# Will this change to a Trainium2 kernel pass its check?

The kernel runs 3 model parts in a row (tinyllama, hgrn, minicpm2) on the 8 cores of one Trainium2 chip. It is written with Tile and Bass and kept as a source tree under src/, which a build step joins into one file. The check builds it, runs it in the instruction-level simulator with the race detector on, and compares the outputs with a reference. The source before the change passes.

## The change

~~~diff
--- a/src/minicpm2/ffn.py
+++ b/src/minicpm2/ffn.py
@@ -16,7 +16,7 @@
     return [
         Load(w_down, strips(w_down[:, 0 : HID_TILES - 1, :], rows(src[0:full, :]), 3) + strips(w_down[SKIP:P, HID_TILES - 1, :], src[full:HID, :], 3)),
     ]
-def run(kit):
+def run(kit, meanwhile):
     nc = kit.nc
     gate, up = kit.kept.pop("m_w_gu")
     x1 = kit.kept["m_x1"]
@@ -40,6 +40,7 @@
     nc.scalar.activation(act[:], both[:, 0], ACT.Silu)
     nc.vector.tensor_mul(hid[:], act[:], both[:, 1])
     down(kit, kit.kept.pop("m_w_down"), hid)
+    meanwhile()
 def down(kit, w_down, hid):
     nc = kit.nc
     last, got = kit.take("m_last"), kit.boxes.next(0, B, KT)
--- a/src/schedule.py
+++ b/src/schedule.py
@@ -38,8 +38,7 @@
         with tc.manual_schedule(engines={PE, POOL}):
             first_loads(kit)
             first_layer(kit)
-            second_layer(kit)
-            third_layer(kit)
+            third_layer(kit, second_layer(kit))
 def first_loads(kit):
     push = kit.stream.push
     push(t_embed.loads(kit))
@@ -97,25 +96,20 @@
     t_ffn.close(kit, 1)
     h_enter.send(kit, 1)
     h_enter.send_sums(kit, 1)
-    h_oproj.run(kit, 0)
     push(m_ffn.loads(kit) + m_qkv.loads(kit) + m_oproj.loads(kit), after=project(kit, 1))
-    behind = h_ffn.gate_up(kit, 0)
-    behind.held = True
-    up = behind.steps()
-    steps.run(up[:2])
-    h_oproj.run(kit, 1)
-    behind.held = False
-    behind.send()
-    steps.run(up[2:])
-    ahead = h_ffn.gate_up(kit, 1)
-    up = ahead.steps()
+    for c in range(COUNT):
+        h_oproj.run(kit, c)
+    behind, ahead = (h_ffn.gate_up(kit, c) for c in range(COUNT))
+    steps.run(behind.steps()[:2])
     m_setup.blanks(kit)
-    steps.run(up)
-    with kit.tc.issue_after(ahead.made.ins):
+    steps.run(ahead.steps())
+    steps.run(behind.steps()[2:])
+    with kit.tc.issue_after(behind.made.ins):
         m_qkv.double(kit)
-    for c in range(COUNT):
-        steps.run(h_ffn.down(kit, c).steps())
+    rest = h_ffn.down(kit, 0).steps()
+    steps.run(h_ffn.down(kit, 1).steps())
     m_qkv.enter(kit)
+    return rest
 def project(kit, c):
     groups = h_project.steps(kit, c)
     first = groups[0]()
@@ -123,16 +117,15 @@
     steps.run(groups[1:])
     h_oproj.send(kit, c, after=kept)
     return first
-def third_layer(kit):
+def third_layer(kit, rest):
     done = Outputs(kit)
-    toks = [done.turn(c, kit.kept["h_y"][c]) for c in range(COUNT)]
     outputs.store_kept(kit, 0, kit.outs[0])
     kit.stream.push(m_cache.value_loads(kit) + m_ffn.down_loads(kit), after=m_qkv.run(kit))
     m_attention.scores(kit)
     m_attention.mix(kit)
-    mark = m_oproj.run(kit, meanwhile=lambda: outputs.store_kept(kit, 1, kit.outs[0]))
+    mark = m_oproj.run(kit, meanwhile=lambda: steps.run(rest))
     for c in range(COUNT):
-        done.store(c, toks[c], kit.outs[1], after=mark)
-    m_ffn.run(kit)
+        done.store(c, done.turn(c, kit.kept["h_y"][c]), kit.outs[1], after=mark)
+    m_ffn.run(kit, meanwhile=lambda: outputs.store_kept(kit, 1, kit.outs[0]))
     m_close.run(kit)
 
~~~

## Review

In src/schedule.py, the down steps of chunk 0 move into m_oproj.run and done.turn moves after it. Which calls stand around second_layer and third_layer in src/schedule.py, and in which order, before the change?

~~~text
$ cat -n src/schedule.py | sed -n '1,80p'
1	from src.common import boxes, consts, outputs, steps, workspace
2	from src.common.arena import Arena
3	from src.common.banks import Banks
4	from src.common.chunks import COUNT
5	from src.common.evac import Evac
6	from src.common.exchange import Line
7	from src.common.kit import Kit
8	from src.common.outputs import Outputs
9	from src.common.stream import Stream
10	from src.common.types import PE, POOL
11	from src.hgrn import enter as h_enter
12	from src.hgrn import ffn as h_ffn
13	from src.hgrn import oproj as h_oproj
14	from src.hgrn import plan as h_plan
15	from src.hgrn import project as h_project
16	from src.hgrn import vectors as h_vectors
17	from src.minicpm2 import attention as m_attention
18	from src.minicpm2 import cache as m_cache
19	from src.minicpm2 import close as m_close
20	from src.minicpm2 import ffn as m_ffn
21	from src.minicpm2 import oproj as m_oproj
22	from src.minicpm2 import plan as m_plan
23	from src.minicpm2 import qkv as m_qkv
24	from src.minicpm2 import setup as m_setup
25	from src.tinyllama import attention as t_attention
26	from src.tinyllama import embed as t_embed
27	from src.tinyllama import ffn as t_ffn
28	from src.tinyllama import oproj as t_oproj
29	from src.tinyllama import plan as t_plan
30	from src.tinyllama import qkv as t_qkv
31	from src.tinyllama import vectors as t_vectors
32	def run(tc, ins, outs):
33	    plan = [*consts.PLAN, *workspace.PLAN, *boxes.PLAN, *outputs.PLAN, *t_plan.PLAN, *h_plan.PLAN, *m_plan.PLAN]
34	    with tc.sbuf_pool(name="arena", bufs=1) as sbuf, tc.psum_pool(name="banks", bufs=1) as psum:
35	        arena = Arena(sbuf, plan)
36	        mail = boxes.Boxes(arena)
37	        kit = Kit(tc, tc.nc, ins, outs, arena, Banks(psum), Stream(tc), mail, Line(tc, mail.all()))
38	        with tc.manual_schedule(engines={PE, POOL}):
39	            first_loads(kit)
40	            first_layer(kit)
41	            second_layer(kit)
42	            third_layer(kit)
43	def first_loads(kit):
44	    push = kit.stream.push
45	    push(t_embed.loads(kit))
46	    kit.start()
47	    push(t_embed.small_loads(kit) + t_qkv.loads(kit))
48	    kit.find_core()
49	    push(t_oproj.loads(kit))
50	def vectors(kit):
51	    t_vectors.add(kit)
52	    h_vectors.add(kit)
53	    m_setup.vectors(kit)
54	    return kit.vectors.loads()
55	def first_layer(kit):
56	    push = kit.stream.push
57	    t_qkv.double_key(kit)
58	    t_embed.run(kit)
59	    t_qkv.run(kit)
60	    loads = t_ffn.loads(kit)
61	    push(vectors(kit) + m_cache.key_loads(kit) + loads[:4])
62	    t_attention.start(kit)
63	    t_attention.scores(kit, 2)
64	    t_attention.scores(kit, 1)
65	    t_attention.mix(kit, 2)
66	    t_attention.scores(kit, 0)
67	    t_attention.mix(kit, 1)
68	    t_oproj.send(kit, 1)
69	    t_attention.mix(kit, 0)
70	    t_oproj.send(kit, 0)
71	    kit.vectors.finish()
72	    h_project.biases(kit)
73	    m_setup.matrices(kit)
74	    evac = Evac(kit.nc)
75	    m_cache.turn_keys(kit, evac, range(0, 6))
76	    for c in range(COUNT):
77	        t_oproj.run(kit, c)
78	    m_cache.turn_keys(kit, evac, range(6, 12))
79	    wave = t_ffn.gate_up(kit, 0).wave_steps(4)
80	    mark = wave[0]()
~~~

Lines 38-42 put all layers under manual_schedule for PE and POOL, in source order; the printed part ends at line 80 in first_layer, so second_layer was not shown except in the diff's hunks. The diff moves h_ffn.gate_up and h_ffn.down, imported at line 12 from src/hgrn/ffn.py. What do gate_up and down touch there?

~~~text
$ cat -n src/hgrn/ffn.py | sed -n '1,80p'
1	from src.common import glu, norms
2	from src.common.stream import Load
3	from src.common.types import CORES, P
4	from src.common.weights import Weights, rows, zipped
5	from src.hgrn.config import D, HID_TILES, KT, OWN, OWNERS
6	def loads(kit):
7	    kit.kept["h_w_gu"] = pair = [Weights(kit, f"h_w_{name}", KT, 1) for name in ("gate", "up")]
8	    return zipped(*[w.loads((0, rows(kit.ins[f"hgrn_w_m{name}"]))) for w, name in zip(pair, ("gate", "up"))])
9	def down_loads(kit):
10	    tile = kit.take("h_w_down.0")
11	    kit.kept["h_w_down"] = Weights(kit, "h_w_down", CORES * len(HID_TILES), 1, [tile])
12	    return [Load(tile, ((tile[:], rows(kit.ins["hgrn_w_mdown"][:, kit.own_clipped(OWN, D)])),))]
13	def gate_up(kit, c):
14	    gx_all, ss_all = kit.kept["h_feed"][c]
15	    rstd, hid = kit.take(f"h_rstd{c}"), kit.take(f"h_hid{c}")
16	    factors = norms.Factors(kit, ss_all[0:OWNERS], f"h_rstd_col{c}", rstd, D)
17	    feed = [(k, gx_all[:, k // 2, k % 2, :]) for k in range(KT)]
18	    return glu.GateUp(kit, feed, kit.kept["h_w_gu"], HID_TILES, factors, hid, box(kit, c))
19	def box(kit, c):
20	    return kit.boxes.hidden(c)
21	def down(kit, c):
22	    y = kit.take(f"h_y{c}")
23	    kit.kept.setdefault("h_y", []).append(y)
24	    return glu.Down(kit, box(kit, c), kit.kept["h_w_down"], HID_TILES, kit.kept["h_x1"][c][:], y[:])
~~~

Lines 18-24 show gate_up and down built from glu.GateUp and glu.Down, with y appended to h_y in call order, and the box taken from kit.boxes.hidden; held and made were not shown. Which steps, sends and banks does src/common/glu.py, imported at line 1, give GateUp and Down?

~~~text
$ cat -n src/common/glu.py | sed -n '30,109p'
30	        for i, ps in enumerate(self.banks):
31	            now = self.halves(i, ps)
32	            late and late()
33	            late = now
34	        late()
35	    def tile(self, i):
36	        nc, lo, t = self.kit.nc, self.tiles[i], self.hid.shape[-1]
37	        if i == 0:
38	            self.factors.sums()
39	        ps = self.kit.bank("acc", [P, 2, t])
40	        for half, w in enumerate(self.weights):
41	            done = accumulate(nc, ps[:, half, :], [(w.at(k, lo, P), x) for k, x in self.feed])
42	        if i == 0:
43	            self.factors.spread()
44	        self.halves(i, ps)()
45	        return done
46	    def send(self):
47	        while self.waiting:
48	            i = self.waiting.pop(0)
49	            self.kit.line.gather(self.box[:, :, i : i + 2, :], self.hid[:, i : i + 2, :])
50	    def halves(self, i, ps):
51	        nc, t = self.kit.nc, self.hid.shape[-1]
52	        both, act = self.kit.glu_work(t)
53	        nc.vector.tensor_mul(both[:], ps[:], self.factors.out[:].unsqueeze(1).to_broadcast([P, 2, t]))
54	        nc.scalar.activation(act[:], both[:, 0, :], ACT.Silu)
55	        def join():
56	            self.made = nc.vector.tensor_mul(self.hid[:, i, :], act[:], both[:, 1, :])
57	            if self.box is not None and i % 2:
58	                self.waiting.append(i - 1)
59	                self.held or self.send()
60	        return join
61	def parts(kit, name, hid, w_down, part):
62	    tiles = range(hid.shape[1])
63	    def group(s):
64	        cols = [(2 * s + j) * P for j in range(2)]
65	        return [(lambda bank, j=j: bank[:, j, :], [(w_down.at(i, col, P), hid[:, i, :]) for i in tiles]) for j, col in enumerate(cols)]
66	    groups = [(group(s), part[:, s]) for s in range(part.shape[1])]
67	    kit.pipeline.run(name, groups, [P, 2, hid.shape[-1]], [hid, *w_down.tiles], kit.boxes.hid)
68	def close(kit, got, x1, out):
69	    nc = kit.nc
70	    ps = kit.bank("tr", list(x1.shape))
71	    for r in range(got.shape[1]):
72	        nc.tensor.matmul(ps[:].rearrange("p j t -> p (j t)"), kit.consts.ident[:], got[:, r].rearrange("p j t -> p (j t)"), start=r == 0, stop=r == got.shape[1] - 1)
73	    return nc.vector.tensor_add(out, ps[:], x1)
74	class Down:
75	    def __init__(self, kit, box, w_down, tiles, x1, out):
76	        self.kit, self.box, self.w, self.tiles, self.x1, self.out = kit, box, w_down, tiles, x1, out
77	        self.arrived = {}
78	    def steps(self):
79	        pairs = range(0, len(self.tiles), 2)
80	        return [*[lambda i=i: self.pair(i) for i in pairs], self.leave]
81	    def pair(self, first):
82	        nc, t, last = self.kit.nc, self.out.shape[-1], len(self.tiles)
83	        if first == 0:
84	            self.ps = self.kit.bank("acc", [P, 2, t])
85	        for r in range(self.box.shape[1]):
86	            for i in range(first, min(first + 2, last)):
87	                for j in range(2):
88	                    begin, end = first == r == i == j == 0, r == self.box.shape[1] - 1 and i == last - 1
89	                    lhsT = self.w.at(r * last + i, j * P, P)
90	                    done = nc.tensor.matmul(self.ps[:, j, :], lhsT, self.box[:, r, i, :], start=begin, stop=end, skip_group_check=True)
91	                    self.arrived.setdefault(first // 2, done)
92	    def leave(self):
93	        self.kit.nc.vector.tensor_add(self.out, self.ps[:], self.x1)
~~~

Lines 78-93 show Down.steps as matmuls into one acc bank from the box and then leave, a vector add of ps and x1; line 46-49 gathers the hidden halves by kit.line.gather. The box is kit.boxes.hidden(c). In src/common/boxes.py, named by import boxes at line 1 of src/schedule.py, where are boxes placed, and who shares one?

~~~text
$ cat -n src/common/boxes.py | sed -n '1,70p'
1	from src.common.arena import Buf, each
2	from src.common.chunks import BLOCK, COUNT, STARTS, T, TOKENS, WIDTHS
3	from src.common.types import BF16, CORES, P
4	HID_TILES = 4
5	PLAN = [
6	    *[b for i in range(2) for b in each(f"box{i}", (P, CORES, 2, T), BF16, "start", "end")],
7	    *[b for i in range(2) for b in each(f"row_box{i}", (CORES, 2, T), BF16, "start", "end")],
8	    Buf("hid_box", (P, CORES * HID_TILES * TOKENS), BF16, "start", "end"),
9	]
10	class Boxes:
11	    def __init__(self, arena):
12	        self.wide = [[arena.take(f"box{i}{c}") for i in range(2)] for c in range(COUNT)]
13	        self.rows = [[arena.take(f"row_box{i}{c}") for i in range(2)] for c in range(COUNT)]
14	        self.hid = arena.take("hid_box")
15	        self.turn, self.row_turn = [0] * COUNT, [0] * COUNT
16	    def all(self):
17	        pairs = [box for kind in (self.wide, self.rows) for pair in kind for box in pair]
18	        return [box[:] for box in (*pairs, self.hid)]
19	    def next(self, c, width=None, parts=2):
20	        box = self.wide[c][self.turn[c] % 2]
21	        self.turn[c] += 1
22	        width = width or WIDTHS[c]
23	        flat = box[:].rearrange("p r j t -> p (r j t)")
24	        return flat[:, 0 : CORES * parts * width].rearrange("p (r j t) -> p r j t", r=CORES, j=parts)
25	    def next_row(self, c):
26	        box = self.rows[c][self.row_turn[c] % 2]
27	        self.row_turn[c] += 1
28	        return box[:]
29	    def outputs(self):
30	        n = CORES * 2 * P
31	        flat = [self.hid[0:BLOCK, i * n : (i + 1) * n] for i in range(self.hid.shape[1] // n)]
32	        return [x.rearrange("p (r f) -> p r f", r=CORES) for x in flat]
33	    def spare(self, c):
34	        n = CORES * 2
35	        return self.hid[:, n * STARTS[c] : n * (STARTS[c] + WIDTHS[c])].rearrange("p (r j t) -> p r j t", r=CORES, j=2)
36	    def hidden(self, c):
37	        n = CORES * HID_TILES
38	        return self.hid[:, n * STARTS[c] : n * (STARTS[c] + WIDTHS[c])].rearrange("p (r i t) -> p r i t", r=CORES, i=HID_TILES)
~~~

Lines 29-38 answer it: outputs(), spare(c) and hidden(c) are all views of the one hid_box, so they share its bytes. Hazard one is chunk 0's late read of hidden(0) against another view's writes. In src/common/outputs.py, imported at line 8 of src/schedule.py, which views do turn, store and store_kept use, and when?

~~~text
$ cat -n src/common/outputs.py | sed -n '1,70p'
1	from src.common.arena import Buf, each
2	from src.common.chunks import BLOCK, BLOCKS, H, STARTS, T
3	from src.common.types import BF16, CORES, P
4	PLAN = [
5	    *each("y_tok", (BLOCK, H, 2 * P), BF16, "h_ffn1", "m_close"),
6	    *each("y_keep", (P, CORES, 2, T), BF16, "h_project", "m_ffn"),
7	    Buf("y_all", (BLOCK, max(BLOCKS), CORES * 2 * P), BF16, "h_close", "m_close"),
8	]
9	def keep(kit, c, y_all):
10	    tile = kit.kept[f"y_keep{c}"] = kit.take(f"y_keep{c}")
11	    return kit.nc.scalar.copy(tile[:], y_all)
12	def store_kept(kit, c, out):
13	    nc, y, tok = kit.nc, kit.kept.pop(f"y_keep{c}"), kit.arena.again("y_all")
14	    for i in range(BLOCKS[c]):
15	        for lo in range(0, CORES, 4):
16	            ps = kit.bank("tr", [BLOCK, 8, P], dtype=BF16)
17	            for r in range(lo, lo + 4):
18	                for j in range(2):
19	                    nc.tensor.transpose(ps[:, 2 * (r - lo) + j, :], y[:, r, j, i * BLOCK : (i + 1) * BLOCK], kit.consts.ident[:])
20	            nc.scalar.copy(tok[:, i, lo * 2 * P : (lo + 4) * 2 * P], ps[:].rearrange("p k f -> p (k f)"))
21	        row = STARTS[c] + i * BLOCK
22	        nc.sync.dma_start(out=out[row : row + BLOCK, :], in_=tok[:, i, :])
23	class Outputs:
24	    def __init__(self, kit):
25	        self.kit, self.places = kit, kit.boxes.outputs()
26	    def turn(self, c, y):
27	        nc = self.kit.nc
28	        tok = self.kit.take(f"y_tok{c}")
29	        ps = self.kit.bank("tr", [BLOCK, BLOCKS[c], 2, P], dtype=BF16)
30	        for i in range(BLOCKS[c]):
31	            for j in range(2):
32	                nc.tensor.transpose(ps[:, i, j, :], y[:, j, i * BLOCK : (i + 1) * BLOCK], self.kit.consts.ident[:])
33	        nc.scalar.copy(tok[:], ps[:].rearrange("p i j f -> p i (j f)"))
34	        return tok
35	    def store(self, c, tok, out, after=None):
36	        owners = out.shape[-1] // (2 * P)
37	        for i in range(BLOCKS[c]):
38	            got, lo = self.places.pop(0), STARTS[c] + i * BLOCK
39	            self.kit.line.gather(got, tok[:, i, :], "R p f -> S p R f", after)
40	            done = self.kit.nc.sync.dma_start(out=out[lo : lo + BLOCK, :].rearrange("p (r f) -> p r f", r=owners), in_=got[:, 0:owners, :])
41	        return done
~~~

Outputs.store (lines 35-41) gathers into pieces of hid_box with after, and turn fills y_tok; store_kept (lines 12-22) uses no view of hid_box, but its y_keep is planned only to m_ffn (line 6). In src/minicpm2/oproj.py, imported at src/schedule.py line 21, what is mark, and where does meanwhile stand against its sends?

~~~text
$ cat -n src/minicpm2/oproj.py | sed -n '1,70p'
1	from src.common.matmul import accumulate
2	from src.common.stream import whole
3	from src.common.types import ALU, CORES, P
4	from src.minicpm2.config import B, DEPTH, E, G, KT
5	def loads(kit):
6	    kit.kept["m_w_o"] = w = kit.take("m_w_o")
7	    return [whole(w, kit.ins["minicpm2_w_o"].rearrange("(g e) n -> e g n", e=E), 3)]
8	def run(kit, meanwhile):
9	    nc = kit.nc
10	    w, mix, part, got = kit.kept.pop("m_w_o"), kit.take("m_mix"), kit.take("m_part"), kit.boxes.next(0, B, KT)
11	    one = kit.bank("acc", [E, B * G])
12	    nc.tensor.matmul(one[:], kit.kept["m_mats"][1][:], kit.kept["m_halves"][:], start=True, stop=True)
13	    nc.vector.tensor_copy(mix[:].rearrange("e b g -> e (b g)"), one[:])
14	    ps = kit.bank("acc", [P, KT, B])
15	    for m in range(KT):
16	        accumulate(nc, ps[:, m, :], [(w[:, g, m * P : (m + 1) * P], mix[:, :, g]) for g in range(G)])
17	    nc.scalar.copy(part[:], ps[:])
18	    kit.line.gather(got, part[:])
19	    meanwhile()
20	    kit.kept["m_x1"] = x1 = kit.take("m_x1")
21	    return add_parts(kit, got, kit.kept["m_x"], x1[:])
22	def add_parts(kit, got, x, out):
23	    nc = kit.nc
24	    ps = kit.bank("acc", [P, KT, B])
25	    mark = accumulate(nc, ps[:].rearrange("p k b -> p (k b)"), [(kit.consts.ident[:], got[:, r].rearrange("p k b -> p (k b)")) for r in range(CORES)])
26	    nc.vector.scalar_tensor_tensor(out, ps[:], DEPTH, x, ALU.mult, ALU.add)
27	    return mark
~~~

Lines 18-25 show part is gathered first, then meanwhile (chunk 0's down) runs, then mark accumulates got from each core; so mark on one core follows another core's part, not its down reads. Does gather in exchange.Line (src/schedule.py line 6) add a receiver handshake, or order writes only by after?

~~~text
$ cat -n src/common/exchange.py | sed -n '1,80p'
1	from src.common.stream import SYNC
2	from src.common.types import CORES
3	CHIP = [list(range(CORES))]
4	MOVES = 48
5	SPREAD = "R p j t -> S p R j t"
6	DEAL = "R p S j t -> S p R j t"
7	ROWS = "R p d t -> S (R p) d t"
8	class Line:
9	    def __init__(self, tc, boxes):
10	        self.tc = tc
11	        with tc.collective(replica_groups=CHIP, shared_outs=boxes, sems=MOVES, stream="line") as self.cc:
12	            self.cc.wait_entry_barrier(synchronizes=boxes)
13	            self.free = list(self.cc.sems)
14	    def gather(self, dst, src, pattern=SPREAD, after=None):
15	        self._move(dst, src, after, repeat=pattern)
16	    def scatter(self, dst, src, pattern=DEAL):
17	        self._move(dst, src, None, rearrange=pattern)
18	    def _move(self, dst, src, after, **form):
19	        sem = self.free.pop(0)
20	        inc = self.cc.remote_dma_broadcast_einops(dst, src, remote_sem=sem, **form)
21	        if after is not None:
22	            self.tc.add_manual_dep(self.cc.last_trigger.ins, after.ins.name, SYNC, reason="leave the DMA engines to the others")
23	        self.cc.wait_inc(sem, inc, acquire=[dst])
~~~

Lines 14-23 show no receiver handshake: a move has its own semaphore and orders its trigger by after alone, unless the library call adds more. Hazards: remote store writes against chunk 0's down reads of hid_box, and late life of h_w_down, h_x1, h_y and y_keep. Which bytes do chunk constants give, and which stages bound these tiles?

~~~text
$ grep -rnE 'h_w_down|h_x1|"h_y|h_hid|"m_w_down|^(H|T|COUNT|BLOCK|BLOCKS|STARTS|WIDTHS|TOKENS|STAGES|ORDER|CORES|TIMES|P)\b.*=|boxes\.(spare|hid|outputs)|wait_entry|"m_oproj", "|"m_ffn"' src
src/minicpm2/plan.py:13:    *weights.bufs("m_w_gate", KT, HID, 1, "h_mix", "m_ffn"),
src/minicpm2/plan.py:14:    *weights.bufs("m_w_up", KT, HID, 1, "h_mix", "m_ffn"),
src/minicpm2/plan.py:15:    Buf("m_w_down", (P, HID_TILES, D), BF16, "h_close", "m_ffn"),
src/minicpm2/plan.py:21:    Buf("m_sq", (P, KT, B), BF16, "m_qkv", "m_ffn"),
src/minicpm2/plan.py:36:    Buf("m_part", (P, KT, B), BF16, "m_mix", "m_ffn"),
src/minicpm2/plan.py:38:    Buf("m_gx", (P, KT, B), BF16, "m_ffn", "m_ffn"),
src/minicpm2/plan.py:39:    Buf("m_sq2", (P, KT, B), BF16, "m_ffn", "m_ffn"),
src/minicpm2/plan.py:40:    Buf("m_rstd2", (B, 1), F32, "m_ffn", "m_ffn"),
src/minicpm2/plan.py:41:    Buf("m_rstd2_split", (B, 2, 1), BF16, "m_ffn", "m_ffn"),
src/minicpm2/plan.py:42:    Buf("m_rstd_t", (P, B), F32, "m_ffn", "m_ffn"),
src/minicpm2/plan.py:43:    Buf("m_both", (P, 2, HID_TILES, B), F32, "m_ffn", "m_ffn"),
src/minicpm2/plan.py:44:    Buf("m_act", (P, HID_TILES, B), F32, "m_ffn", "m_ffn"),
src/minicpm2/plan.py:45:    Buf("m_hid", (P, HID_TILES, B), BF16, "m_ffn", "m_ffn"),
src/minicpm2/plan.py:46:    Buf("m_last", (P, KT, B), BF16, "m_ffn", "m_close"),
src/minicpm2/ffn.py:7:STARTS = [*range(0, (HID_TILES - 1) * P, P), HID - P]
src/minicpm2/ffn.py:13:    w_down = kit.kept["m_w_down"] = kit.take("m_w_down")
src/minicpm2/ffn.py:42:    down(kit, kit.kept.pop("m_w_down"), hid)
src/minicpm2/cache.py:9:    kit.kept["m_k_sb"] = keys = kit.boxes.hid[:, 0 : B * n].rearrange("p (b n) -> p b n", n=n)
src/minicpm2/cache.py:11:    return [Load(kit.boxes.hid, tuple((keys[:, i : i + step], src[:, i : i + step]) for i in range(0, B, step)))]
src/minicpm2/qkv.py:25:    kit.nc.vector.tensor_copy(last[:], kit.kept["h_y"][COUNT - 1][:, :, WIDTHS[-1] - B :])
src/schedule.py:128:    toks = [done.turn(c, kit.kept["h_y"][c]) for c in range(COUNT)]
src/common/outputs.py:6:    *each("y_keep", (P, CORES, 2, T), BF16, "h_project", "m_ffn"),
src/common/outputs.py:25:        self.kit, self.places = kit, kit.boxes.outputs()
src/common/epochs.py:1:ORDER = (
src/common/epochs.py:19:    "m_ffn",
src/common/chunks.py:1:TOKENS = 384
src/common/chunks.py:2:WIDTHS = (256, 128)
src/common/chunks.py:3:STARTS = (0, 256)
src/common/chunks.py:4:COUNT = len(WIDTHS)
src/common/chunks.py:6:BLOCK = 128
src/common/chunks.py:7:BLOCKS = tuple(w // BLOCK for w in WIDTHS)
src/common/chunks.py:8:T, H = "t", "h"
src/common/exchange.py:12:            self.cc.wait_entry_barrier(synchronizes=boxes)
src/common/types.py:5:P = 128
src/common/types.py:6:CORES = 8
src/common/glu.py:67:    kit.pipeline.run(name, groups, [P, 2, hid.shape[-1]], [hid, *w_down.tiles], kit.boxes.hid)
src/tinyllama/ffn.py:24:    part, got = kit.boxes.spare(c), kit.boxes.next(c)
src/hgrn/plan.py:12:    *weights.bufs("h_w_down", CORES * len(HID_TILES), OWN, 1, "t_wave3", "h_close"),
src/hgrn/plan.py:21:    *each("h_x1", (P, 2, T), F32, "h_mix", "h_close"),
src/hgrn/plan.py:27:    *each("h_hid", (P, len(HID_TILES), T), BF16, "h_ffn", "h_close"),
(49 lines in all)
~~~

The constants place hidden(0) at columns 0 to 8192 (8 x 4 x 256) of hid_box, and each output place takes 2048 columns, so three places end at 6144, inside it. The plan also ends h_w_down and h_x1 at h_close, before their late use by chunk 0's down in m_oproj.run. What does Arena.take, from src/schedule.py line 2, do to a tile whose stages have ended?

~~~text
$ cat -n src/common/arena.py | sed -n '1,80p'
1	from dataclasses import dataclass
2	from concourse import mybir
3	from src.common.chunks import BLOCK, COUNT, H, fill
4	from src.common.epochs import INDEX
5	ALIGN = 64
6	LIMIT = 212_736
7	SMALL = 1024
8	SEED = 7
9	@dataclass(frozen=True)
10	class Buf:
11	    name: str
12	    shape: tuple
13	    dtype: object
14	    born: str
15	    dies: str
16	    @property
17	    def bytes(self):
18	        n = mybir.dt.size(self.dtype)
19	        for extent in self.shape[1:]:
20	            n *= extent
21	        return -(-n // ALIGN) * ALIGN
22	    def meets(self, other):
23	        return INDEX[self.born] <= INDEX[other.dies] and INDEX[other.born] <= INDEX[self.dies]
24	def each(name, shape, dtype, born, dies):
25	    return [Buf(f"{name}{c}", fill(shape, c), dtype, born, dies) for c in range(COUNT)]
26	def split_col(name, born, dies):
27	    out = each(name, (BLOCK, H), mybir.dt.float32, born, dies)
28	    return out + [Buf(f"{name}{c}_split", fill((BLOCK, 2, H), c), mybir.dt.bfloat16, born, dies) for c in range(COUNT)]
29	def fit(order):
30	    at, top, placed = {}, 0, []
31	    for b in order:
32	        spot = 0
33	        for lo, hi in sorted((at[p.name], at[p.name] + p.bytes) for p in placed if p.meets(b)):
34	            if spot + b.bytes <= lo:
35	                break
36	            spot = max(spot, hi)
37	        at[b.name] = spot
38	        top = max(top, spot + b.bytes)
39	        placed.append(b)
40	    return at, top
41	def pack(bufs, rounds=600):
42	    order = sorted(bufs, key=lambda b: (b.bytes < SMALL, INDEX[b.born] - INDEX[b.dies], -b.bytes))
43	    large = sum(b.bytes >= SMALL for b in bufs)
44	    at, top = fit(order)
45	    seed = SEED
46	    for _ in range(rounds):
47	        if top <= LIMIT:
48	            break
49	        seed = (seed * 1103515245 + 12345) % 2**31
50	        i, j = seed // 7 % large, seed // 7919 % large
51	        trial = list(order)
52	        trial.insert(j, trial.pop(i))
53	        found = fit(trial)
54	        if found[1] <= top:
55	            order, (at, top) = trial, found
56	    assert top <= LIMIT, f"the plan needs {top} bytes a partition"
57	    return at
58	class Arena:
59	    def __init__(self, pool, bufs):
60	        self.pool, self.bufs, self.at = pool, {b.name: b for b in bufs}, pack(bufs)
61	        assert len(self.bufs) == len(bufs), "two buffers of one name"
62	    def take(self, name):
63	        b = self.bufs.pop(name)
64	        return self.pool.tile(list(b.shape), b.dtype, name=name, offset=self.at[name])
65	    def again(self, name):
66	        b = self.bufs[name]
67	        return self.pool.tile(list(b.shape), b.dtype, name=name, offset=self.at[name])
68	    def take_chunks(self, name, count):
69	        return [self.take(f"{name}{i}") for i in range(count)]
~~~

Lines 62-67 show take and again place a tile at its planned offset with no check of its stages, and line 23 lets tiles share bytes once stages do not meet. The h_close end of h_w_down and h_x1 therefore matters. Which tiles in src/minicpm2/plan.py, with lines 13-46 partly printed by the grep, are born later and taken before chunk 0's down?

~~~text
$ cat -n src/minicpm2/plan.py | sed -n '1,60p'
1	from src.common import weights
2	from src.common.arena import Buf
3	from src.common.types import BF16, CORES, F32, P
4	from src.minicpm2.config import B, D, E, G, HEADS, HID, HID_TILES, KT, PAIRS, PAST, POS_TILES
5	ROW = PAST + 1
6	QKV = G * 2 * E + 2 * E + E
7	PLAN = [
8	    Buf("m_v_sb", (P, B, POS_TILES * E), BF16, "h_close", "m_attend"),
9	    Buf("m_kT", (P, PAIRS, ROW), BF16, "t_mix", "m_attend"),
10	    Buf("m_w_once", (P, KT, (G + 2) * E), BF16, "h_ffn", "h_ffn1"),
11	    Buf("m_w_qkv", (P, KT, QKV), BF16, "h_ffn1", "m_qkv"),
12	    Buf("m_w_o", (E, G, D), BF16, "h_ffn", "m_mix"),
13	    *weights.bufs("m_w_gate", KT, HID, 1, "h_mix", "m_ffn"),
14	    *weights.bufs("m_w_up", KT, HID, 1, "h_mix", "m_ffn"),
15	    Buf("m_w_down", (P, HID_TILES, D), BF16, "h_close", "m_ffn"),
16	    Buf("m_rot", (P, P), BF16, "start", "m_qkv"),
17	    Buf("m_pick", (P, E), BF16, "start", "m_mix"),
18	    Buf("m_spread", (B, HEADS), BF16, "start", "m_attend"),
19	    Buf("m_qb", (P, (PAIRS + 1) * HEADS), BF16, "h_ffn1", "m_attend"),
20	    Buf("m_x_own", (P, 2, B), BF16, "h_close", "m_qkv"),
21	    Buf("m_sq", (P, KT, B), BF16, "m_qkv", "m_ffn"),
22	    Buf("m_xg", (P, KT, B), BF16, "m_qkv", "m_qkv"),
23	    Buf("m_rstd_col", (B, 1), F32, "m_qkv", "m_qkv"),
24	    Buf("m_rstd_split", (B, 2, 1), BF16, "m_qkv", "m_qkv"),
25	    Buf("m_rstd", (P, B), F32, "m_qkv", "m_qkv"),
26	    Buf("m_raw", (P, G + 1, B), BF16, "m_qkv", "m_qkv"),
27	    Buf("m_v_new", (B, 2, E), BF16, "m_qkv", "m_attend"),
28	    Buf("m_v_rep", (HEADS, P), BF16, "m_qkv", "m_attend"),
29	    Buf("m_p", (HEADS, ROW), BF16, "m_attend", "m_attend"),
30	    Buf("m_top", (HEADS, 1), F32, "m_attend", "m_attend"),
31	    Buf("m_sum", (HEADS, 1), F32, "m_attend", "m_attend"),
32	    Buf("m_pT", (P, POS_TILES + 3, HEADS), BF16, "m_attend", "m_attend"),
33	    Buf("m_diag", (HEADS, 2, HEADS), BF16, "h_ffn1", "m_attend"),
34	    Buf("m_halves", (P, HEADS), BF16, "m_attend", "m_mix"),
35	    Buf("m_mix", (E, B, G), BF16, "m_mix", "m_mix"),
36	    Buf("m_part", (P, KT, B), BF16, "m_mix", "m_ffn"),
37	    Buf("m_x1", (P, KT, B), F32, "m_mix", "m_close"),
38	    Buf("m_gx", (P, KT, B), BF16, "m_ffn", "m_ffn"),
39	    Buf("m_sq2", (P, KT, B), BF16, "m_ffn", "m_ffn"),
40	    Buf("m_rstd2", (B, 1), F32, "m_ffn", "m_ffn"),
41	    Buf("m_rstd2_split", (B, 2, 1), BF16, "m_ffn", "m_ffn"),
42	    Buf("m_rstd_t", (P, B), F32, "m_ffn", "m_ffn"),
43	    Buf("m_both", (P, 2, HID_TILES, B), F32, "m_ffn", "m_ffn"),
44	    Buf("m_act", (P, HID_TILES, B), F32, "m_ffn", "m_ffn"),
45	    Buf("m_hid", (P, HID_TILES, B), BF16, "m_ffn", "m_ffn"),
46	    Buf("m_last", (P, KT, B), BF16, "m_ffn", "m_close"),
47	    Buf("m_y", (P, KT, B), BF16, "m_close", "end"),
48	    Buf("m_y_tok", (B, D), BF16, "m_close", "end"),
49	]
~~~

Lines 21-37 show later tiles such as m_p, m_pT, m_sq and m_part that may lie on h_w_down's or h_x1's bytes, though the offsets were not shown. Two rules decide: whether a remote write waits for another core's readers, and what Tile does with a tile that a newer one overlaps. Which pages in docs state them?

~~~text
$ grep -rnE 'shared_outs|remote_dma_broadcast|wait_entry_barrier|overlapp|offset=|released tile|use.after.release|other core.*(read|still)|peer.*read' docs
(library or docs, not printed)
~~~

The grep pointed to docs/trainium-docs/programming-models/02-tile.md lines 29-65 and 87: tiles placed with offset= may overlap, and line 87 speaks of other cores' writes into a tile and the signal that allows them. What do lines 44-92 say of a late use of an overlapped older tile, and of remote writes against readers?

~~~text
$ cat -n docs/trainium-docs/programming-models/02-tile.md | sed -n '44,92p'
(library or docs, not printed)
~~~

Page 02-tile.md says of tiles placed with offset= that a tile's first write is held until the last use of the tiles written before it on the same bytes. In exchange.py the boxes are listed in shared_outs once, at construction, and the gather that was read shows no further signal after the late down. Offsets of h_w_down and h_x1 stayed unread, so that risk stays open. Does the simulator report the hid_box race?

## Verdict

1. The change moves chunk 0's Down steps from second_layer into meanwhile of m_oproj.run (src/minicpm2/oproj.py:19), behind the gather of part at line 18.
2. Down.pair reads hidden(0) of hid_box on PE (src/common/glu.py:90). By boxes.py:36-38 and chunks.py that is columns 0 to 8192 (8 x 4 x 256). Outputs.store gathers into three places of 2048 columns each, ending at 6144 (boxes.py:29-32, outputs.py:35-41): the bytes are shared.
3. Before, down preceded attention and the part matmuls on PE in the manual order. A part received from a core proved that core's reads finished, and mark (oproj.py:25), which reads every core's part, let the store's gather start safely.
4. Now a core sends part before its down. Mark on core A proves nothing about core B's down reads. Exchange.py:14-23 orders the trigger by after and its source; no handshake was seen there. A's turn reads A's own y and no other core's. A's remote write can meet B's PE read: this should fire as a race.
5. Open: h_w_down and h_x1 are planned to h_close (src/hgrn/plan.py:12, 21). A later tile placed there would wait for the late down, and PE order could then deadlock the build. Arena offsets were not computed, so this is weighed as less likely.
6. y_keep lasts through m_ffn (outputs.py:6), which covers the moved store_kept by plan. The reordered GateUp steps were partly read; their order stays open.

Forecast: data race.

## The check

~~~text
tile_stack_tinyllama_hgrn_minicpm2.py: 47 modules, 1571 lines
E   concourse.bass_interp.WorkerRaceCondition: Worker process crashed during simulation: 1 (exit code 1), 2 (exit code 1), 3 (exit code 1), 4 (exit code 1), 5 (exit code 1), 6 (exit code 1), 7 (exit code 1), 8 (exit code 1)
E   Worker 1 raised bass_rust.RaceCondition: Multi-core race on hid_box_108: prior op issued by core 0, current op issued by core 3 (detected on core 0)
E   WRITE(hid_box_108) without proper synchronization with prior op READ(hid_box_108) which is core 0 PE instruction #3380, but this WRITE is only synchronized with core 0 PE instructions through #3308.
E   Prior Instruction I-2922 :  PE Matmult out=[dt.float32@acc141_2886_set+256:[[512, 128], [1, 256]]] in=[dt.bfloat16@hid_box_108_set+768:[[12288, 128], [1, 256]], dt.bfloat16@h_w_down.0_1666_set+896:[[8192, 128], [1, 128]]] start_tensor_calc=False stop_tensor_calc=False tile_size=(128, 128) tile_position=(0, 0) ldweights=False  layer=timed_kernel
E   Current Instruction I-2970 :  PL RemoteDMABroadcastHostgenTriggerAnt wait:S[Activation_88]>=94 out=[dt.bfloat16@hid_box_108_set:[[12288, 128], [1, 2048]]] in=[dt.bfloat16@y_tok0_2963_set:[[512, 128], [1, 256]]] contiguous_bytes=512 remote_sem=149 remote_sem_name=collective_24_88 local_sem_update=SyncUpdate(sync_type='semaphore', id=182, ant_name='DMAHOSTGEN1_88', update_mode='sem-add-imm', update_value=16, update_reg=None) src_stride_d=0 src_stride_i=262144 src_stride_j=0 dst_stride_s=512 dst_stride_i=262144 dst_stride_j=0 dim_i=128 dim_j=1 dst_shared=False cce=0 cce_dtype=0 replica_group_size=8 port_peer_only=False  layer=timed_kernel
E   Prior READ AP: PhysicalAccessPattern(ap=[[12288, 128], [1, 256]], offset=768, dtype=dt.bfloat16, dynamic_ap_info=None, memref='hid_box_108', memsetref='hid_box_108_set', shape_register=None, bass_ap=None)
E   Current WRITE AP: PhysicalAccessPattern(ap=[[12288, 128], [1, 256]], offset=768, dtype=dt.bfloat16, dynamic_ap_info=None, memref='hid_box_108', memsetref='hid_box_108_set', shape_register=None, bass_ap=None)
E   Shadow view of prior READ:2163
E   Shadow view of current WRITE:2163
E   Prior Instruction Traceback:
E     File "test_sim_stack_tinyllama_hgrn_minicpm2.py", line 1161, in test_tile_stack_tinyllama_hgrn_minicpm2
E       _rtest()
E     File "test_sim_stack_tinyllama_hgrn_minicpm2.py", line 867, in test_tile_stack_tinyllama_hgrn_minicpm2
E       _ret = tile_stack_tinyllama_hgrn_minicpm2_kernel(tc, ins, outs)
E     File "src/main.py:8, in tile_stack_tinyllama_hgrn_minicpm2_kernel
E       schedule__run(tc, ins, outs)
E     File "src/schedule.py:41, in schedule__run
E       schedule__third_layer(kit, schedule__second_layer(kit))
E     File "src/schedule.py:126, in schedule__third_layer
E       mark = minicpm2_oproj__run(kit, meanwhile=lambda: common_steps__run(rest))
E     File "src/minicpm2/oproj.py:19, in minicpm2_oproj__run
E       meanwhile()
E     File "src/schedule.py:126, in <lambda>
E       mark = minicpm2_oproj__run(kit, meanwhile=lambda: common_steps__run(rest))
E     File "src/common/steps.py:3, in common_steps__run
E       step()
E     File "src/common/glu.py:80, in <lambda>
E       return [*[lambda i=i: self.pair(i) for i in pairs], self.leave]
E     File "src/common/glu.py:90, in pair
E       done = nc.tensor.matmul(self.ps[:, j, :], lhsT, self.box[:, r, i, :], start=begin, stop=end, skip_group_check=True)
E   Current Instruction Traceback:
E     File "test_sim_stack_tinyllama_hgrn_minicpm2.py", line 1161, in test_tile_stack_tinyllama_hgrn_minicpm2
E       _rtest()
E     File "test_sim_stack_tinyllama_hgrn_minicpm2.py", line 867, in test_tile_stack_tinyllama_hgrn_minicpm2
E       _ret = tile_stack_tinyllama_hgrn_minicpm2_kernel(tc, ins, outs)
E     File "src/main.py:8, in tile_stack_tinyllama_hgrn_minicpm2_kernel
E       schedule__run(tc, ins, outs)
E     File "src/schedule.py:41, in schedule__run
E       schedule__third_layer(kit, schedule__second_layer(kit))
E     File "src/schedule.py:128, in schedule__third_layer
...
E       trigger = self.tc.nc.gpsimd.remote_dma_broadcast_einops(
E     File "concourse/bass.py", line 830, in remote_dma_broadcast_einops
E   (The other workers' errors are in this exception's `raised`, and on stderr.)
1 failed
~~~

## Finding the cause

The simulator reported it: core 3's store gather into hid_box raced core 0's PE read of columns 768 to 1024, lowered from glu.py line 90 through oproj.py line 19, and was synchronized only through core 0's PE instruction 3308. m_ffn.run, in the diff, calls down and then meanwhile: what does down send and return that could prove the read done?

~~~text
$ cat -n src/minicpm2/ffn.py | sed -n '17,65p'
17	        Load(w_down, strips(w_down[:, 0 : HID_TILES - 1, :], rows(src[0:full, :]), 3) + strips(w_down[SKIP:P, HID_TILES - 1, :], src[full:HID, :], 3)),
18	    ]
19	def run(kit, meanwhile):
20	    nc = kit.nc
21	    gate, up = kit.kept.pop("m_w_gu")
22	    x1 = kit.kept["m_x1"]
23	    gx, sq, col, rstd = kit.take("m_gx"), kit.take("m_sq2"), kit.take("m_rstd2"), kit.take("m_rstd_t")
24	    nc.vector.tensor_mul(gx[:], x1[:], kit.vectors.cols_of("m_g_m", KT).unsqueeze(2).to_broadcast([P, KT, B]))
25	    nc.scalar.activation(sq[:], x1[:], ACT.Square)
26	    sums = kit.bank("acc", [B, 1])
27	    accumulate(nc, sums[:], [(sq[:, k, :], kit.consts.ones_col[:]) for k in range(KT)])
28	    norms.finish(kit, col[:], sums[:], 1.0 / D)
29	    halves = kit.take("m_rstd2_split")
30	    norms.split(kit, col[:], halves)
31	    both, act, hid = kit.take("m_both"), kit.take("m_act"), kit.take("m_hid")
32	    pair = [kit.bank("acc", [P, HID_TILES, B]) for _ in range(2)]
33	    for ps, w in zip(pair, (gate, up)):
34	        for i, lo in enumerate(STARTS):
35	            accumulate(nc, ps[:, i, :], [(w.at(k, lo, P), gx[:, k, :]) for k in range(KT)])
36	        if w is gate:
37	            norms.spread(kit, halves, rstd[:])
38	    for half, ps in enumerate(pair):
39	        nc.vector.tensor_mul(both[:, half], ps[:], rstd[:].unsqueeze(1).to_broadcast([P, HID_TILES, B]))
40	    nc.scalar.activation(act[:], both[:, 0], ACT.Silu)
41	    nc.vector.tensor_mul(hid[:], act[:], both[:, 1])
42	    down(kit, kit.kept.pop("m_w_down"), hid)
43	    meanwhile()
44	def down(kit, w_down, hid):
45	    nc = kit.nc
46	    last, got = kit.take("m_last"), kit.boxes.next(0, B, KT)
47	    ps = kit.bank("acc", [P, KT, B])
48	    for m in range(KT):
49	        accumulate(nc, ps[:, m, :], [(w_down[:, i, m * P : (m + 1) * P], hid[:, i, :]) for i in range(HID_TILES)])
50	    nc.scalar.copy(last[:], ps[:])
51	    kit.line.gather(got, last[:])
52	    kit.kept["m_last_all"] = got
~~~

The same message names the late down at src/schedule.py line 126 as the reader. Down might also run in the wait of an exchange earlier than part's. m_qkv.enter stands right before the return of rest in the diff: what does src/minicpm2/qkv.py send in enter, and where does run first need it?

~~~text
$ cat -n src/minicpm2/qkv.py | sed -n '1,75p'
1	from src.common import norms
2	from src.common.chunks import COUNT, WIDTHS
3	from src.common.matmul import accumulate
4	from src.common.stream import Load
5	from src.common.types import ACT, P
6	from src.common.weights import rows
7	from src.minicpm2.config import B, D, E, G, KT, OWNERS, PAIRS, PAST, SCALE
8	Q, K = G * 2 * E, 2 * E
9	def loads(kit):
10	    kit.kept["m_w_once"] = once = kit.take("m_w_once")
11	    q, k, v = (rows(kit.ins[f"minicpm2_w_{name}"]) for name in "qkv")
12	    n = G * E
13	    return [Load(once, ((once[:, :, 0:n], q), (once[:, :, n : n + E], k), (once[:, :, n + E :], v)))]
14	def double(kit):
15	    once, w = kit.kept.pop("m_w_once"), kit.take("m_w_qkv")
16	    heads = once[:, :, 0 : (G + 1) * E].rearrange("p k (g e) -> p k g e", e=E)
17	    twice = w[:, :, 0 : Q + K].rearrange("p k (g d e) -> p k g d e", g=G + 1, d=2)
18	    for d in range(2):
19	        kit.nc.vector.tensor_copy(twice[:, :, :, d, :], heads)
20	    kit.nc.vector.tensor_copy(w[:, :, Q + K :], once[:, :, (G + 1) * E :])
21	    kit.kept["m_w_qkv"] = w
22	def enter(kit):
23	    x = kit.boxes.next(COUNT - 1, B)
24	    last = kit.take("m_x_own")
25	    kit.nc.vector.tensor_copy(last[:], kit.kept["h_y"][COUNT - 1][:, :, WIDTHS[-1] - B :])
26	    kit.line.gather(x, last[:])
27	    kit.kept["m_x"] = x[:, 0:OWNERS].rearrange("p r j t -> p (r j) t")
28	def run(kit):
29	    nc = kit.nc
30	    x, w = kit.kept["m_x"], kit.kept.pop("m_w_qkv")
31	    rot = kit.kept["m_mats"][0]
32	    sq, xg, rstd, col = (kit.take(f"m_{name}") for name in ("sq", "xg", "rstd", "rstd_col"))
33	    nc.vector.tensor_mul(xg[:], x, kit.vectors.cols_of("m_g_a", KT).unsqueeze(2).to_broadcast([P, KT, B]))
34	    nc.scalar.activation(sq[:], x, ACT.Square)
35	    sums = kit.bank("tr", [B, 1])
36	    first = accumulate(nc, sums[:], [(sq[:, k, :], kit.consts.ones_col[:]) for k in range(KT)])
37	    norms.finish(kit, col[:], sums[:], 1.0 / D)
38	    halves = kit.take("m_rstd_split")
39	    norms.split(kit, col[:], halves)
40	    ps = kit.bank("acc", [P, G + 1, B])
41	    for g in range(G + 1):
42	        accumulate(nc, ps[:, g, :], [(w[:, k, g * P : (g + 1) * P], xg[:, k, :]) for k in range(KT)])
43	    norms.spread(kit, halves, rstd[:])
44	    raw, turned = kit.take("m_raw"), kit.bank("acc", [P, G + 1, B])
45	    nc.vector.tensor_mul(raw[:], ps[:], rstd[:].unsqueeze(1).to_broadcast([P, G + 1, B]))
46	    nc.tensor.matmul(turned[:], rot[:], raw[:], start=True, stop=True)
47	    place(kit, turned)
48	    values(kit, xg, w, col)
49	    return first
50	def place(kit, turned):
51	    nc, qb, kT = kit.nc, kit.kept["m_qb"], kit.kept["m_kT"]
52	    slots = qb[:].rearrange("p (i s) -> p i s", s=2 * G * (PAIRS + 1))
53	    for half in range(2):
54	        part = slice(E * half, E * half + E)
55	        src = turned[part].rearrange("p g (i d) -> p d i g", d=2)[:, half]
56	        nc.vector.tensor_scalar_mul(slots[part, :, G * half : G * half + G], src[:, :, 0:G], SCALE)
57	        nc.vector.tensor_copy(kT[part, :, PAST], src[:, :, G])
58	def values(kit, xg, w, col):
59	    nc = kit.nc
60	    v_new, v_rep = kit.take("m_v_new"), kit.take("m_v_rep")
61	    ps = kit.bank("acc", [B, E])
62	    accumulate(nc, ps[:], [(xg[:, k, :], w[:, k, Q + K :]) for k in range(KT)])
63	    nc.scalar.mul(v_new[:], ps[:].unsqueeze(1).to_broadcast([B, 2, E]), col[:])
64	    rep = kit.bank("acc", [v_rep.shape[0], P])
65	    nc.tensor.matmul(rep[:], kit.kept["m_mats"][2][:], v_new[:], start=True, stop=True)
66	    nc.scalar.copy(v_rep[:], rep[:])
67	    kit.kept["m_v_rep"] = v_rep
~~~

qkv.py lines 22-27 show enter gathers m_x_own, taken from chunk 1's y, and run first needs x at line 33; ffn.py lines 50-51 show the later m_last gather, but it returns no mark. Chunk 0's down could fill enter's wait instead. Which lines in src/schedule.py now pass rest and hold the two meanwhile calls?

~~~text
$ cat -n src/schedule.py | sed -n '94,135p'
94	    t_ffn.down(kit, 1)
95	    project(kit, 0)
96	    t_ffn.close(kit, 1)
97	    h_enter.send(kit, 1)
98	    h_enter.send_sums(kit, 1)
99	    push(m_ffn.loads(kit) + m_qkv.loads(kit) + m_oproj.loads(kit), after=project(kit, 1))
100	    for c in range(COUNT):
101	        h_oproj.run(kit, c)
102	    behind, ahead = (h_ffn.gate_up(kit, c) for c in range(COUNT))
103	    steps.run(behind.steps()[:2])
104	    m_setup.blanks(kit)
105	    steps.run(ahead.steps())
106	    steps.run(behind.steps()[2:])
107	    with kit.tc.issue_after(behind.made.ins):
108	        m_qkv.double(kit)
109	    rest = h_ffn.down(kit, 0).steps()
110	    steps.run(h_ffn.down(kit, 1).steps())
111	    m_qkv.enter(kit)
112	    return rest
113	def project(kit, c):
114	    groups = h_project.steps(kit, c)
115	    first = groups[0]()
116	    kept = outputs.keep(kit, c, kit.kept["h_in"][c][0])
117	    steps.run(groups[1:])
118	    h_oproj.send(kit, c, after=kept)
119	    return first
120	def third_layer(kit, rest):
121	    done = Outputs(kit)
122	    outputs.store_kept(kit, 0, kit.outs[0])
123	    kit.stream.push(m_cache.value_loads(kit) + m_ffn.down_loads(kit), after=m_qkv.run(kit))
124	    m_attention.scores(kit)
125	    m_attention.mix(kit)
126	    mark = m_oproj.run(kit, meanwhile=lambda: steps.run(rest))
127	    for c in range(COUNT):
128	        done.store(c, done.turn(c, kit.kept["h_y"][c]), kit.outs[1], after=mark)
129	    m_ffn.run(kit, meanwhile=lambda: outputs.store_kept(kit, 1, kit.outs[0]))
130	    m_close.run(kit)
~~~

The race message leaves the results of the reordered GateUp steps unjudged, since the run stopped before the outputs were compared, and lines 30-60 of glu.py were read without the class head. Whether steps may be called twice and run with another chunk between them decides if a fix to rest is enough. What do lines 1-34 of src/common/glu.py show of steps?

~~~text
$ cat -n src/common/glu.py | sed -n '1,34p'
1	from src.common import norms
2	from src.common.matmul import accumulate
3	from src.common.types import ACT, P
4	class GateUp:
5	    def __init__(self, kit, feed, weights, tiles, factors, hid, box=None):
6	        self.kit, self.feed, self.weights, self.tiles, self.factors, self.hid = kit, feed, weights, tiles, factors, hid
7	        self.box = box
8	        self.waiting, self.held = [], False
9	    def steps(self):
10	        return [lambda i=i: self.tile(i) for i in range(len(self.tiles))]
11	    def wave_steps(self, parts):
12	        return [*[lambda n=n: self.wave(n, parts) for n in range(parts)], self.settle]
13	    def wave(self, n, parts):
14	        nc, t = self.kit.nc, self.hid.shape[-1]
15	        if n == 0:
16	            self.banks = [self.kit.bank("acc", [P, 2, t]) for _ in self.tiles]
17	            self.factors.sums()
18	        lo, hi = len(self.feed) * n // parts, len(self.feed) * (n + 1) // parts
19	        done = []
20	        for ps, first in zip(self.banks, self.tiles):
21	            for at, (k, x) in enumerate(self.feed[lo:hi], lo):
22	                for half, w in enumerate(self.weights):
23	                    last = at == len(self.feed) - 1
24	                    done.append(nc.tensor.matmul(ps[:, half, :], w.at(k, first, P), x, start=at == half == 0, stop=last, skip_group_check=True))
25	        if n == 0:
26	            self.factors.spread()
27	        return done[0]
28	    def settle(self):
29	        late = None
30	        for i, ps in enumerate(self.banks):
31	            now = self.halves(i, ps)
32	            late and late()
33	            late = now
34	        late()
~~~

In lines 109-129 of src/schedule.py, rest is returned behind enter, store_kept(0) fills the wait at line 122, and line 126 runs rest too late. Lines 9-10 of glu.py build steps afresh at each call. Does running rest at line 122, with store_kept(0) moved into the wait of part's gather, let part's arrival prove each core's down reads?

The message names core 3's trigger I-2970, which writes y_tok0 into hid_box, and core 0's PE matmul I-2922, chunk 0's down reading hid_box columns 768 to 1024. Line 126 of src/schedule.py, set by the change, runs rest as meanwhile of m_oproj.run, so src/minicpm2/oproj.py gathers part at line 18 before the down at line 19. Core 3's mark at line 25 needs part from core 0, which core 0 sends before its down reads. Outputs.store then triggers on core 3 after that mark and after core 3's own y. Neither proves core 0's down reads done, hence synchronized only through PE instruction 3308. Before the change, down stood ahead of the part matmuls on PE, and part's arrival covered it.

~~~diff
--- a/src/schedule.py
+++ b/src/schedule.py
@@ -119,11 +119,11 @@
     return first
 def third_layer(kit, rest):
     done = Outputs(kit)
-    outputs.store_kept(kit, 0, kit.outs[0])
+    steps.run(rest)
     kit.stream.push(m_cache.value_loads(kit) + m_ffn.down_loads(kit), after=m_qkv.run(kit))
     m_attention.scores(kit)
     m_attention.mix(kit)
-    mark = m_oproj.run(kit, meanwhile=lambda: steps.run(rest))
+    mark = m_oproj.run(kit, meanwhile=lambda: outputs.store_kept(kit, 0, kit.outs[0]))
     for c in range(COUNT):
         done.store(c, done.turn(c, kit.kept["h_y"][c]), kit.outs[1], after=mark)
     m_ffn.run(kit, meanwhile=lambda: outputs.store_kept(kit, 1, kit.outs[0]))
~~~

The check likely passes. Chunk 0's down now runs on PE behind enter's gather and ahead of the part matmuls, so part's arrival, through mark, orders each remote store write into hid_box after those reads. The y_keep tiles last through m_ffn, so moving store_kept of chunk 0 likely opens no new hazard.

~~~text
tile_stack_tinyllama_hgrn_minicpm2.py: 47 modules, 1571 lines
Relative error of output 0 in the simulator: 4.787e-03
Relative error of output 1 in the simulator: 6.377e-03
Relative error of output 2 in the simulator: 6.126e-03
1 passed
~~~

The fix was run again with one part left out at a time (lines of the changed kernel):
- src/schedule.py:122: needed; without it: E   KeyError: 'y_keep0'
- src/schedule.py:126: needed; without it: E   concourse.bass_interp.WorkerRaceCondition: Worker process crashed during simulation: 1 (exit code 1), 2 (exit code 1), 4 (exit code 1), 5 (exit code 1), 6 (exit code 1), 7 (exit code 1), 8 (exit c

## Why

In the changed src/schedule.py chunk 0's down is the meanwhile of m_oproj.run, so src/minicpm2/oproj.py gathers part (line 18) before down's PE matmuls read hid_box. Another core's mark waits for that part, which proves nothing about those reads; Outputs.store then writes hid_box columns that hidden(0) also covers. The first run shows it: core 3's trigger I-2970 raced core 0's matmul I-2922, synchronized with core 0's PE only through #3308. With down at line 122, ahead of the part matmuls, the check passed. Without line 126's change a race was raised again, its tile not printed; without line 122's, only a KeyError, silent on the race. In these runs a race was raised where reads of chunk 0's down stood after part's gather, and the check passed where all of them stood before it.

Read before the verdict: src/schedule.py:1-80, src/hgrn/ffn.py:1-80, src/common/glu.py:30-109, src/common/boxes.py:1-70, src/common/outputs.py:1-70, src/minicpm2/oproj.py:1-70, src/common/exchange.py:1-80, src/common/arena.py:1-80, src/minicpm2/plan.py:1-60, docs/trainium-docs/programming-models/02-tile.md:44-92.
